# Will this change to a Trainium2 kernel pass its check?

The kernel runs 3 model parts in a row (pythia410, gru, glmedge) on the 8 cores of one Trainium2 chip. It is written with Tile and Bass and kept as a source tree under src/, which a build step joins into one file. The check builds it, runs it in the instruction-level simulator with the race detector on, and compares the outputs with a reference. The source before the change passes.

## The change

~~~diff
--- a/src/common/exchange.py
+++ b/src/common/exchange.py
@@ -18,4 +18,8 @@
         for i in range(min(self.k, self.depth)):
             turns = (self.k - i - 1) // self.depth + 1
             lane.wait((self.sent[i], inc * turns), (self.arrive[i], 16 * turns))
+def hello(tc, lanes):
+    heard, told = tc.alloc_semaphore("hello"), tc.alloc_semaphore("hello_told")
+    ins = lanes.pool.eng.remote_sem_update_broadcast(heard, told)
+    return (heard, ins.ins.remote_sem_inc()), (told, ins.ins.local_sem_inc())
 
--- /dev/null
+++ b/src/common/sections.py
@@ -0,0 +1,14 @@
+import re
+def touched(nc, before, tensors):
+    body = [i for b in nc.m.functions[0].blocks for i in b.instructions][before:]
+    names = {n for i in body for n in re.findall(r"@([\w/]+?)_set", str(i))}
+    print("NAMES", sorted(names)[:5], [t.name for t in tensors][:5], len(names))
+    return [t[:] if len(t.shape) < 2 else t[(slice(None),) * len(t.shape)] for t in tensors if t.name in names]
+def count(nc):
+    return sum(len(b.instructions) for b in nc.m.functions[0].blocks)
+def close(lanes, fin):
+    for lane in (lanes.pe, lanes.act, lanes.dve, lanes.pool, lanes.sp):
+        if lane.n:
+            lane.wait((lane.sem, lane.n))
+        lane.eng.nop().then_inc(fin, 1)
+
--- a/src/gru/loads.py
+++ b/src/gru/loads.py
@@ -1,10 +1,10 @@
 from src.common.names import P, bass
-def vectors(v, stream, i):
+def vectors(v, stream, i, pid):
     for name in ("g_m", "b_m", "b_mup", "b_o", "b_mdown"):
         v.load(stream, "g_" + name, i[name][:])
+    for g in range(3):
+        v.load(stream, f"g_b_in{g}", i["b_in"][bass.ds(pid * P + g * 1024, P)])
 def recurrent(m, stream, i, pid):
-    b = i["b_in"].rearrange("(o c) -> o c", o=1)
-    m.brow_in = [stream.load(m.brow[:, g, :], b[:, bass.ds(pid * P + g * 1024, P)]) for g in range(3)]
     m.h0_in = [stream.load(m.h0[:, 0:8, :], i["h0"].rearrange("b (k p) -> b k p", p=P)),
                stream.load(m.h0[:, 8, :], i["h0"][:, bass.ds(pid * P, P)])]
     for w, k in (("win", "w_in"), ("wbk", "w_back")):
--- a/src/gru/mlp.py
+++ b/src/gru/mlp.py
@@ -71,6 +71,6 @@
     r = act.mark(act.eng.copy(m.rows[0:n, :], out))
     bank.free = (r,)
     dst = y1d[s0 * B:s1 * B, :].rearrange("p (r c) -> p r c", c=P)
-    m.rows_in, m.rows_sent = X.rows1.gather(dst, m.rows[0:n, :], "R p c -> S p R c", r)
+    m.rows_in[s0], m.rows_sent = X.rows1.gather(dst, m.rows[0:n, :], "R p c -> S p R c", r)
     yield 0.07
 
--- a/src/gru/plan.py
+++ b/src/gru/plan.py
@@ -4,7 +4,7 @@
 def table():
     gates = [(k, (P, B), F32) for k in ("rb", "nt", "z", "u", "v", "w", "state")]
     return [("win", (P, KT, 3, P), BF16), ("wbk", (P, KT, 3, P), BF16), ("wo", (P, KT, P), BF16), ("wup", (P, KT, 2 * P), BF16),
-            ("wdn", (P, 2 * KT, P), BF16), ("brow", (1, 3, P), BF16), ("h0", (B, 9, P), BF16), ("hT", (P, STEPS + 1, KT, B), BF16),
+            ("wdn", (P, 2 * KT, P), BF16), ("bcol", (P, 3, B), BF16), ("h0", (B, 9, P), BF16), ("hT", (P, STEPS + 1, KT, B), BF16),
             ("th", (P, 2 * B), F32), ("mine", (P, 2, B), BF16), *gates, ("bup", (P, 2), F32),
             ("x1", (P, STEPS * B), F32), ("x1b", (P, P), BF16), ("xa", (P, KT, P), BF16), ("cc", (P, KT, P), BF16),
             ("sq", (P, KT, P), BF16), ("rs", (P, 3, P), F32), ("hid", (P, 2, P), BF16), ("hg", (P, CORES, 2, P), BF16),
@@ -14,5 +14,6 @@
     m = SimpleNamespace(**t)
     m.bank_free, m.sent, m.state_in, m.th_free, m.h_in = [None] * 2, [None] * 2, None, None, {}
     m.x1b_sent = m.hid_sent = m.rows_sent = m.yg_sent = None
+    m.rows_in = {}
     return m, end
 
--- a/src/gru/prepare.py
+++ b/src/gru/prepare.py
@@ -2,8 +2,12 @@
 from src.common.pe import chain, turn
 from src.common.fold import fold
 from src.gru.config import B, KT
-def state(L, m, k, ring):
+def state(L, m, v, k, ring):
     pe, dve = L.pe, L.dve
+    dve.wait(v.ready)
+    for g in range(3):
+        ins = dve.eng.tensor_copy(m.bcol[:, g, :], v.bf16(f"g_b_in{g}").to_broadcast([P, B]))
+    m.bcol_in = dve.mark(ins)
     bank = ring.take(pe)
     pe.wait(k.ready, *m.h0_in)
     out = bank.bf16(BF16, 9, B)
--- a/src/gru/steps.py
+++ b/src/gru/steps.py
@@ -2,12 +2,12 @@
 from src.gru.config import B, KT
 def drive(L, m, k, xg, xg_in, s):
     pe, bank = L.pe, m.banks[s % 2]
-    pe.wait(xg_in[s // 2], m.bank_free[s % 2], *m.brow_in, *m.win_in, k.ready)
+    pe.wait(xg_in[s // 2], m.bank_free[s % 2], m.bcol_in, *m.win_in, k.ready)
     for g in range(3):
-        out = bank.f32(4, B)[:, g, :]
-        pe.eng.matmul(out, m.brow[0:1, g, :], k.ones[0:1, 0:B], start=(g == 0), stop=False)
+        if g == 0:
+            pe.eng.matmul(bank.f32(3 * B), k.ident[:], m.bcol[:].rearrange("p g b -> p (g b)"), start=True, stop=False)
         for i in range(KT):
-            pe.eng.matmul(out, m.win[:, i, g, :], xg[:, i, s * B:(s + 1) * B], start=False, stop=False)
+            pe.eng.matmul(bank.f32(4, B)[:, g, :], m.win[:, i, g, :], xg[:, i, s * B:(s + 1) * B], start=False, stop=False)
         yield 0.3
 def step(L, m, X, s):
     pe, act, dve = L.pe, L.act, L.dve
--- a/src/main.py
+++ b/src/main.py
@@ -4,9 +4,10 @@
 from src.common import consts
 from src.common.arena import SIZE, Arena
 from src.common.banks import Ring, all_banks
-from src.common.exchange import Channel
+from src.common.exchange import Channel, hello
 from src.common.lanes import Lanes
 from src.common.names import BF16, F32, P
+from src.common.sections import close, count, touched
 from src.common.stream import Stream
 from src.common.vectors import Vectors
 from src.common.vectors import table as vector_table
@@ -35,15 +36,31 @@
         print("arena end", at, "of", SIZE)
         banks = all_banks(nc, stack)
         w.ring, w.g.banks = Ring(banks[0:6]), banks[6:8]
-        with tc.tile_critical(name="all"):
-            w.L = L = Lanes(tc)
-            w.S, w.Q = Stream(tc, L.sp, "w", 16), Stream(tc, L.act, "v", 12)
-            w.X = SimpleNamespace(**{n: Channel(tc, L, n, d) for n, d in CHANNELS.items()})
-            w.v = Vectors(w.k)
-            w.k.ready = consts.make(L, w.k)
-            schedule.everything(w)
-            for ch in vars(w.X).values():
-                ch.settle(L.pool)
-        for o, d in zip(outs, (w.y0d, w.y1d, w.y2d)):
-            nc.sync.dma_start(out=o[:, :], in_=d[:, :])
+        tensors = [r.t for r in banks] + [t for m in (w.k, w.p, w.g, w.e) for t in vars(m).values() if hasattr(t, "manual_sbuf_range")]
+        store(tc, w, outs, schedule.parts(w), tensors + [w.y0d, w.y1d, w.y2d])
+def start(tc, w):
+    w.L = L = Lanes(tc)
+    w.S, w.Q = Stream(tc, L.sp, "w", 16), Stream(tc, L.act, "v", 12)
+    w.X = SimpleNamespace(**{n: Channel(tc, L, n, d) for n, d in CHANNELS.items()})
+    w.v = Vectors(w.k)
+    w.hello = hello(tc, L)
+    w.k.ready = consts.make(L, w.k)
+def store(tc, w, outs, parts, tensors):
+    fin, more = tc.alloc_semaphore("fin"), True
+    while more:
+        done, before = {}, count(tc.nc)
+        with tc.tile_critical(done=done):
+            if not hasattr(w, "L"):
+                start(tc, w)
+            rows, marks = next(parts)
+            more = rows[-1][2] != outs[rows[-1][0]].shape[0] or rows[-1][0] != 2
+            w.L.pool.wait(*marks)
+            if not more:
+                for ch in vars(w.X).values():
+                    ch.settle(w.L.pool)
+                w.L.pool.wait(*w.hello)
+            close(w.L, fin)
+            done[fin, 5] = touched(tc.nc, before, tensors)
+        for n, first, last in rows:
+            tc.nc.sync.dma_start(out=outs[n][first:last, :], in_=(w.y0d, w.y1d, w.y2d)[n][first:last, :])
 
--- a/src/pythia410/ln.py
+++ b/src/pythia410/ln.py
@@ -1,5 +1,4 @@
 from src.common.names import ALU, BF16, P
-from src.common.norms import rsqrt
 from src.common.pe import turn
 from src.pythia410.config import EPS, KT, D
 def norm(L, m, k, ring, X, j):
@@ -12,8 +11,12 @@
     dve.wait(a)
     a = dve.mark(e.bn_aggr(m.mv[0:n, j, :], m.st[0:n, j].rearrange("p a s -> p (a s)")))
     dve.wait(a)
-    _, r = rsqrt(dve, dve, m.rs[0:n, j:j + 1], m.mv[0:n, j, 1:2], EPS, [m.sc[0:n, i, j:j + 1] for i in range(3)])
-    dve.wait(r)
+    a = dve.mark(e.tensor_scalar(m.rs[0:n, j:j + 1], m.mv[0:n, j, 1:2], EPS, None, op0=ALU.add))
+    dve.wait(a)
+    a = dve.mark(e.reciprocal(m.rs[0:n, j:j + 1], m.rs[0:n, j:j + 1]))
+    act.wait(a)
+    a = act.mark(act.eng.sqrt(m.rs[0:n, j:j + 1], m.rs[0:n, j:j + 1]))
+    dve.wait(a)
     a = dve.mark(e.tensor_scalar(m.xh[0:n, j, :], x, m.mv[0:n, j, 0:1], m.rs[0:n, j:j + 1], op0=ALU.subtract, op1=ALU.mult))
     yield 0.0
     bank = ring.take(pe)
@@ -27,6 +30,12 @@
         m.xs_in[c] = act.mark(act.eng.copy(m.xs[:, c], tx[:, :, 32 * i:32 * i + 32]))
     bank.free = (m.xs_in[c],)
     yield 0.3
+def warm(L, k, ring):
+    bank = ring.take(L.pe)
+    L.pe.wait(k.ready)
+    for _ in range(24):
+        ins = L.pe.eng.matmul(bank.f32(4, P), k.ident[:], k.ones[:].unsqueeze(1).to_broadcast([P, 4, P]), start=True, stop=True)
+    bank.free = (L.pe.mark(ins),)
 def send(m, X, c, *after):
     m.land_in[c], _ = X.xhat.gather(m.land[:, c % 3], m.xs[:, c], "R p k t -> S p R k t", m.xs_in[c], *after)
 def spread(L, m, c):
--- a/src/pythia410/plan.py
+++ b/src/pythia410/plan.py
@@ -5,7 +5,7 @@
     return [("land", (P, 3, CORES, KT, 32), BF16, (0, 3)), ("xT1", (P, KT, CH), BF16, (0, 3)), ("xT0", (P, KT, CH), BF16), ("wqkv", (P, KT, 384), BF16), ("wup", (P, KT, 512), BF16), ("xb", (P, 2, 2, CH), BF16), ("sq", (P, 2, 2, CH), BF16), ("tn", (P, 2, 2, CH), BF16)]
 def back():
     return [("bqkv", (P, 6, 64), F32), ("brow", (1, 3, P), BF16), ("bup", (P, 4), F32), ("bout", (P, 1), F32),
-            ("vecb", (P, 38), BF16), ("vec", (P, 38), F32), ("cs", (P, 2, 8, NT), BF16), ("st", (P, 2, 2, 6), F32), ("mv", (P, 2, 2), F32), ("rs", (P, 2), F32), ("sc", (P, 3, 2), F32),
+            ("vecb", (P, 38), BF16), ("vec", (P, 38), F32), ("cs", (P, 2, 8, NT), BF16), ("st", (P, 2, 2, 6), F32), ("mv", (P, 2, 2), F32), ("rs", (P, 2), F32), 
             ("fr", (P, 2, 4, 16), F32), ("m4", (P, 2, 4, 4, 8), F32), ("qb", (P, 2, 4, 64), BF16),
             ("wdn", (P, 4, D), BF16), ("wo", (P, D), BF16), ("qk", (66, 4, T), BF16), ("va", (P, NT, 2, 65), BF16),
             ("mx", (P, 2, 2, 4), F32), ("nm", (P, 2, 2), BF16), ("xs", (P, CHUNKS, KT, 32), BF16), ("pT", (P, 4, NT, P), BF16, (1, 5)), ("rc", (P, 2, 2), F32),
--- a/src/schedule.py
+++ b/src/schedule.py
@@ -11,7 +11,7 @@
 from src.gru.config import GROUPS
 from src.pythia410 import attend, loads, prepare
 from src.pythia410.down import down
-from src.pythia410.ln import norm, send, spread
+from src.pythia410.ln import norm, send, spread, warm
 from src.pythia410.qkv import qkv
 from src.pythia410.total import total
 from src.pythia410.up import up
@@ -23,29 +23,31 @@
     loads.vectors(p, Q, w.pi)
     loads.small(p, Q, w.pi)
     loads.up_weights(p, S, w.pi)
-    loads.down_weights(p, S, w.pi)
-    A, B, C = norm(L, p, k, ring, w.X, 0), norm(L, p, k, ring, w.X, 1), qkv(L, p, k, ring, 0)
+    A, B, C, U = norm(L, p, k, ring, w.X, 0), norm(L, p, k, ring, w.X, 1), qkv(L, p, k, ring, 0), up(L, p, ring, 0)
+    warm(L, k, ring)
     run(A)
     for c in range(3):
         send(p, w.X, c)
+    S.lane.wait(p.land_in[0])
+    loads.down_weights(p, S, w.pi)
     prepare.qkv(L, p, k, ring)
     prepare.angles(L, p, k, ring)
+    next(B)
+    prepare.up(L, p, ring)
     run(spread(L, p, 0))
-    next(C)
-    next(C)
-    prepare.up(L, p, ring)
-    run(C)
+    for stage in (C, C, U, C, U, C, U):
+        next(stage)
     prepare.constants(L, p, k)
-    run(spread(L, p, 1), up(L, p, ring, 0), B, attend.peaks(L, p, k, ring, 0), attend.peaks(L, p, k, ring, 1))
+    run(spread(L, p, 1), U, B, attend.peaks(L, p, k, ring, 0), attend.peaks(L, p, k, ring, 1))
 def others(w):
     L, k, v, g, e = w.L, w.k, w.v, w.g, w.e
     e_prepare.tables(L, e)
-    g_loads.vectors(v, w.S, w.gi)
+    g_loads.vectors(v, w.S, w.gi, w.pid)
     e_loads.vectors(v, w.S, w.ei)
     e_loads.angles(e, w.S, w.ei)
     yield 0.0
     v.turn(L, w.ring.take(L.pe), k.ident, k.ready)
-    yield from g_prepare.state(L, g, k, w.ring)
+    yield from g_prepare.state(L, g, v, k, w.ring)
     yield from e_prepare.rotation(L, e, k)
 def front(w, c):
     L, p, ring = w.L, w.p, w.ring
@@ -100,15 +102,15 @@
     yield from e_attend.soft(L, e, k, ring)
     yield from e_attend.mix(L, e, ring, w.X)
     yield from output(L, e, k, ring, w.X, w.pid, w.y2d)
-def everything(w):
+def parts(w):
     S, p, g, e = w.S, w.p, w.g, w.e
-    begin(w)
-    g_loads.recurrent(g, S, w.gi, w.pid)
-    loads.columns(p, S, w.pi, w.pid)
     C, G, R, K, E, M = close(w), gru_steps(w), gru_rows(w), glm_keys(w), glm(w), g_prepare.mlp(w.L, g, w.v, w.ring)
     T = late_sends(w)
     def both(c):
         return [(back(w, c), backs(c)), (front(w, c + 1), fronts(c + 1))]
+    begin(w)
+    g_loads.recurrent(g, S, w.gi, w.pid)
+    loads.columns(p, S, w.pi, w.pid)
     phase(both(0), [(others(w), (5, 8, 9, 10))])
     g_loads.mlp(g, S, w.gi)
     phase(both(1), [(C, (5, 7)), (T, (6,)), (K, (8, 15)), (G, (11, 11.2, 11.4, 12, 12.5)), (M, (14,))])
@@ -118,8 +120,12 @@
     e_loads.q_weights(e, S, w.ei, p.xT_in[4], p.xT_done[3])
     phase(both(3), [(G, (0, 0.2, 0.4, 1, 1.5)), (R, (0, 2)), (R, (4, 9, 11, 15)), (C, (5, 7)), (G, (11, 11.2, 11.4, 12, 12.5))])
     e_loads.out_weights(e, S, w.ei, p.xT_done[4])
+    yield [(0, 0, 768), (1, 0, 64)], [p.rows_in[c] for c in range(3)] + [g.rows_in[0]]
     phase([(back(w, 4), backs(4))],
           [(R, (0, 1)), (G, (0, 0.2, 0.4, 1, 1.5)), (C, (5, 6)), (E, (2, 3, 3, 3, 3, 3, 3, 3, 5, 5.5, 6, 7, 8)), (R, (4, 7, 8, 10)), (G, (8, 8.2, 8.4, 9, 9.5))])
-    phase([], [(R, (0, 1)), (E, (0, 1, 1)), (G, (2, 2, 2, 2, 2)), (C, (2.5,)), (R, (3, 4, 5, 6, 7, 8)), (E, (3, 3.5, 4, 5, 6, 7)), (C, (3.5, 6))])
+    phase([], [(R, (0, 1)), (E, (0, 1, 1)), (G, (2, 2, 2, 2, 2)), (C, (2.5,))])
+    yield [(0, 768, 1024), (1, 64, 320)], [p.rows_in[3], g.rows_in[1], g.rows_in[3]]
+    phase([], [(R, (3, 4, 5, 6, 7, 8)), (E, (3, 3.5, 4, 5, 6, 7)), (C, (3.5, 6))])
     run(C, G, K, R, E)
+    yield [(0, 1024, 1280), (1, 320, 512), (2, 0, 48)], []
 
~~~

## Review

The diff splits one critical section in src/main.py into three and adds early stores of y0d and y1d rows. What does src/main.py set up before the section, and what does CHANNELS hold?

~~~text
$ cat -n src/main.py | sed -n '1,60p'
1	from contextlib import ExitStack
2	from types import SimpleNamespace
3	from src import schedule
4	from src.common import consts
5	from src.common.arena import SIZE, Arena
6	from src.common.banks import Ring, all_banks
7	from src.common.exchange import Channel
8	from src.common.lanes import Lanes
9	from src.common.names import BF16, F32, P
10	from src.common.stream import Stream
11	from src.common.vectors import Vectors
12	from src.common.vectors import table as vector_table
13	from src.glmedge import config as e_config
14	from src.glmedge import plan as e_plan
15	from src.gru import config as g_config
16	from src.gru import plan as g_plan
17	from src.pythia410 import config as p_config
18	from src.pythia410 import plan as p_plan
19	CHANNELS = dict(xhat=5, part=2, odd=4, rows=5, state=2, x1=2, hid=2, yg=1, rows1=5, mix=1, y2=1)
20	def input_shard_spec():
21	    return p_config.spec() | g_config.spec() | e_config.spec()
22	def tile_stack_pythia410_gru_glmedge_kernel(tc, ins, outs):
23	    nc = tc.nc
24	    w = SimpleNamespace(pid=nc.partition_id())
25	    w.pi, w.gi, w.ei = ({n.removeprefix(c): a for n, a in ins.items() if n.startswith(c)} for c in (p_config.N, g_config.N, e_config.N))
26	    w.y0d, w.y1d, w.y2d = (nc.dram_tensor(f"y{n}_rows", list(o.shape), BF16) for n, o in enumerate(outs))
27	    base = -(-nc.sbuf_base // 32) * 32
28	    with nc.sbuf_tensor("arena", [P, SIZE // 2], BF16), ExitStack() as stack:
29	        A = Arena(nc, base)
30	        fixed, at = A.table("k", consts.table() + vector_table(), 0)
31	        w.k = SimpleNamespace(**fixed)
32	        w.p, _, at = p_plan.place(A, at)
33	        w.g, at = g_plan.place(A, at)
34	        w.e, at = e_plan.place(A, at)
35	        print("arena end", at, "of", SIZE)
36	        banks = all_banks(nc, stack)
37	        w.ring, w.g.banks = Ring(banks[0:6]), banks[6:8]
38	        with tc.tile_critical(name="all"):
39	            w.L = L = Lanes(tc)
40	            w.S, w.Q = Stream(tc, L.sp, "w", 16), Stream(tc, L.act, "v", 12)
41	            w.X = SimpleNamespace(**{n: Channel(tc, L, n, d) for n, d in CHANNELS.items()})
42	            w.v = Vectors(w.k)
43	            w.k.ready = consts.make(L, w.k)
44	            schedule.everything(w)
45	            for ch in vars(w.X).values():
46	                ch.settle(L.pool)
47	        for o, d in zip(outs, (w.y0d, w.y1d, w.y2d)):
48	            nc.sync.dma_start(out=o[:, :], in_=d[:, :])
~~~

src/main.py lines 38 to 48 run one section and only then three stores on nc.sync; line 19 gives channels rows and rows1 a depth of 5 and xhat 5. Following schedule.everything from line 44: which stages in src/schedule.py send rows to y0d and y1d?

~~~text
$ cat -n src/schedule.py | sed -n '14,93p'
14	from src.pythia410.ln import norm, send, spread
15	from src.pythia410.qkv import qkv
16	from src.pythia410.total import total
17	from src.pythia410.up import up
18	def begin(w):
19	    L, S, Q, k, p, ring = w.L, w.S, w.Q, w.k, w.p, w.ring
20	    loads.tokens(p, S, w.pi, w.pid, 0)
21	    loads.qkv_weights(p, S, w.pi)
22	    loads.tokens(p, S, w.pi, w.pid, 1)
23	    loads.vectors(p, Q, w.pi)
24	    loads.small(p, Q, w.pi)
25	    loads.up_weights(p, S, w.pi)
26	    loads.down_weights(p, S, w.pi)
27	    A, B, C = norm(L, p, k, ring, w.X, 0), norm(L, p, k, ring, w.X, 1), qkv(L, p, k, ring, 0)
28	    run(A)
29	    for c in range(3):
30	        send(p, w.X, c)
31	    prepare.qkv(L, p, k, ring)
32	    prepare.angles(L, p, k, ring)
33	    run(spread(L, p, 0))
34	    next(C)
35	    next(C)
36	    prepare.up(L, p, ring)
37	    run(C)
38	    prepare.constants(L, p, k)
39	    run(spread(L, p, 1), up(L, p, ring, 0), B, attend.peaks(L, p, k, ring, 0), attend.peaks(L, p, k, ring, 1))
40	def others(w):
41	    L, k, v, g, e = w.L, w.k, w.v, w.g, w.e
42	    e_prepare.tables(L, e)
43	    g_loads.vectors(v, w.S, w.gi)
44	    e_loads.vectors(v, w.S, w.ei)
45	    e_loads.angles(e, w.S, w.ei)
46	    yield 0.0
47	    v.turn(L, w.ring.take(L.pe), k.ident, k.ready)
48	    yield from g_prepare.state(L, g, k, w.ring)
49	    yield from e_prepare.rotation(L, e, k)
50	def front(w, c):
51	    L, p, ring = w.L, w.p, w.ring
52	    yield from qkv(L, p, w.k, ring, c)
53	    if c < 4:
54	        yield from spread(L, p, c + 1)
55	    yield from up(L, p, ring, c)
56	    for t in (2 * c, 2 * c + 1):
57	        yield from attend.peaks(L, p, w.k, ring, t)
58	def back(w, c):
59	    L, p, ring = w.L, w.p, w.ring
60	    for f in (attend.shift, attend.weights, attend.mix):
61	        for t in (2 * c, 2 * c + 1):
62	            yield from f(L, p, w.k, ring, t)
63	    yield from attend.turn_mix(L, p, w.k, ring, c)
64	    yield from down(L, p, ring, w.X, c)
65	def fronts(c):
66	    return 7.8 + 0.13 * (4 * c + 3)
67	def backs(c):
68	    return 5.5 + 0.23 * (4 * c + 3)
69	def late_sends(w):
70	    for c in (3, 4):
71	        send(w.p, w.X, c, w.p.recv_in[c - 3])
72	        yield 0.0
73	def close(w):
74	    for c in range(5):
75	        yield from total(w.L, w.p, w.k, w.ring, w.X, c, w.y0d)
76	def gru_steps(w):
77	    for s in range(8):
78	        yield from steps.drive(w.L, w.g, w.k, w.p.xg, w.p.xg_in, s)
79	        yield from steps.step(w.L, w.g, w.X, s)
80	def gru_rows(w):
81	    L, g, ring = w.L, w.g, w.ring
82	    for s0, s1 in GROUPS:
83	        yield from g_mlp.project(L, g, w.v, ring, w.X, w.p.odd, s0, s1)
84	        yield from g_mlp.norm(L, g, w.k, ring, s0, s1)
85	        yield from g_mlp.widen(L, g, ring, w.X, s0, s1)
86	        yield from g_mlp.narrow(L, g, w.v, w.k, ring, w.X, w.y1d, w.e.yg[:], s0, s1)
87	def glm_keys(w):
88	    for q in range(2):
89	        e_loads.keys(w.e, w.S, w.ei, q)
90	    for q in range(6):
91	        yield from e_prepare.keys(w.L, w.e, w.k, w.ring, q)
92	        if q < 4:
93	            e_loads.keys(w.e, w.S, w.ei, q + 2)
~~~

The diff changes the function everything past line 93 of src/schedule.py: what are the old phases there?

~~~text
$ cat -n src/schedule.py | sed -n '94,130p'
94	def glm(w):
95	    L, e, k, ring = w.L, w.e, w.k, w.ring
96	    yield from e_project.rms(L, e, w.v, k, ring, w.pid, w.g.yg_in)
97	    yield from e_project.project(L, e, ring)
98	    yield from e_project.rotate(L, e, k, ring)
99	    yield from e_attend.scores(L, e, k, ring)
100	    yield from e_attend.soft(L, e, k, ring)
101	    yield from e_attend.mix(L, e, ring, w.X)
102	    yield from output(L, e, k, ring, w.X, w.pid, w.y2d)
103	def everything(w):
104	    S, p, g, e = w.S, w.p, w.g, w.e
105	    begin(w)
106	    g_loads.recurrent(g, S, w.gi, w.pid)
107	    loads.columns(p, S, w.pi, w.pid)
108	    C, G, R, K, E, M = close(w), gru_steps(w), gru_rows(w), glm_keys(w), glm(w), g_prepare.mlp(w.L, g, w.v, w.ring)
109	    T = late_sends(w)
110	    def both(c):
111	        return [(back(w, c), backs(c)), (front(w, c + 1), fronts(c + 1))]
112	    phase(both(0), [(others(w), (5, 8, 9, 10))])
113	    g_loads.mlp(g, S, w.gi)
114	    phase(both(1), [(C, (5, 7)), (T, (6,)), (K, (8, 15)), (G, (11, 11.2, 11.4, 12, 12.5)), (M, (14,))])
115	    e_loads.values(e, S, w.ei)
116	    phase(both(2), [(G, (0, 0.2, 0.4, 1, 1.5)), (K, (3, 8, 13, 16)), (R, (4, 9, 11, 15)), (C, (5, 7)), (T, (6,)), (G, (11, 11.2, 11.4, 12, 12.5))])
117	    e_loads.kv_weights(e, S, w.ei)
118	    e_loads.q_weights(e, S, w.ei, p.xT_in[4], p.xT_done[3])
119	    phase(both(3), [(G, (0, 0.2, 0.4, 1, 1.5)), (R, (0, 2)), (R, (4, 9, 11, 15)), (C, (5, 7)), (G, (11, 11.2, 11.4, 12, 12.5))])
120	    e_loads.out_weights(e, S, w.ei, p.xT_done[4])
121	    phase([(back(w, 4), backs(4))],
122	          [(R, (0, 1)), (G, (0, 0.2, 0.4, 1, 1.5)), (C, (5, 6)), (E, (2, 3, 3, 3, 3, 3, 3, 3, 5, 5.5, 6, 7, 8)), (R, (4, 7, 8, 10)), (G, (8, 8.2, 8.4, 9, 9.5))])
123	    phase([], [(R, (0, 1)), (E, (0, 1, 1)), (G, (2, 2, 2, 2, 2)), (C, (2.5,)), (R, (3, 4, 5, 6, 7, 8)), (E, (3, 3.5, 4, 5, 6, 7)), (C, (3.5, 6))])
124	    run(C, G, K, R, E)
~~~

Lines 111 to 124 show that C, which is close(w) over total at line 75, is resumed twice in each of the phases at 114, 116 and 119, then twice at 122 and once at 123 before the second yield of the diff. How many yields has total, and after which one is p.rows_in[c] set?

~~~text
$ cat -n src/pythia410/total.py | sed -n '1,50p'
1	from src.common.names import ACT, ALU, BF16, CORES, P
2	from src.common.pe import turn
3	from src.pythia410.config import CH
4	def total(L, m, k, ring, X, c, y0d):
5	    pe, act, dve = L.pe, L.act, L.dve
6	    bank = ring.take(pe)
7	    s = bank.f32(CH)
8	    pe.wait(m.xc_in, m.recv_in[c])
9	    for j in range(2):
10	        pe.eng.matmul(s[:, j * P:(j + 1) * P], m.xc[:, 2 * c + j, :], k.ident[:], start=(j == 0), stop=False)
11	    for i in range(CORES):
12	        ins = pe.eng.matmul(s, k.ident[:], m.recv[:, i, :], start=False, stop=(i == CORES - 1))
13	    a = pe.mark(ins)
14	    if c < 4:
15	        dve.wait(a)
16	        o = dve.mark(dve.eng.tensor_scalar(m.odd[:, c, :], s[:, 1:CH:2], m.bout[:], None, op0=ALU.add))
17	        m.xg_in[c], m.odd_sent = X.odd.gather(m.xg[:, :, c * P:(c + 1) * P], m.odd[:, c, :], "R p t -> S p R t", o)
18	        act.wait(o)
19	    act.wait(a, m.y_read)
20	    y = act.mark(act.eng.activation(m.y0T[:], s, ACT.Identity, bias=m.bout[:]))
21	    bank.free = (y,)
22	    yield 1.1
23	    bank = ring.take(pe)
24	    pe.wait(y)
25	    out = bank.bf16(BF16, 2, P)
26	    for j in range(2):
27	        ins = turn(pe, out[:, j, :], m.y0T[:, j * P:(j + 1) * P], k.ident)
28	    m.y_read = b = pe.mark(ins)
29	    act.wait(b, m.rows_sent)
30	    r = act.mark(act.eng.copy(m.rowsT[:], out))
31	    bank.free = (r,)
32	    dst = y0d[2 * c * P:(2 * c + 2) * P, :].rearrange("(j p) (r c) -> p j r c", p=P, c=P)
33	    m.rows_in[c], m.rows_sent = X.rows.gather(dst, m.rowsT[:], "R p j c -> S p j R c", r)
34	    yield 0.13
~~~

The stores of the diff rest on the marks that Channel.gather returns and on how settle, hello and the channels count. Following the hunk in src/common/exchange.py: what do gather's marks contain, and which semaphores does each channel slot use?

~~~text
$ cat -n src/common/exchange.py | sed -n '1,40p'
1	class Channel:
2	    def __init__(self, tc, lanes, name, depth=2):
3	        self.pool, self.depth, self.k = lanes.pool, depth, 0
4	        self.arrive = [tc.alloc_semaphore(f"{name}_arrive{i}") for i in range(depth)]
5	        self.sent = [tc.alloc_semaphore(f"{name}_sent{i}") for i in range(depth)]
6	    def gather(self, dst, src, pattern, *after):
7	        return self._send(dst, src, dict(repeat=pattern), after)
8	    def swap(self, dst, src, pattern, *after):
9	        return self._send(dst, src, dict(rearrange=pattern), after)
10	    def _send(self, dst, src, how, after):
11	        g, (turn, i) = self.pool.eng, divmod(self.k, self.depth)
12	        self.k += 1
13	        self.pool.wait(*after)
14	        ins = g.remote_dma_broadcast_einops(dst, src, remote_sem=self.arrive[i], local_sem=self.sent[i], **how)
15	        return (self.arrive[i], 16 * (turn + 1)), (self.sent[i], g.remote_dma_broadcast_local_sem_inc * (turn + 1))
16	    def settle(self, lane):
17	        inc = self.pool.eng.remote_dma_broadcast_local_sem_inc
18	        for i in range(min(self.k, self.depth)):
19	            turns = (self.k - i - 1) // self.depth + 1
20	            lane.wait((self.sent[i], inc * turns), (self.arrive[i], 16 * turns))
~~~

The diff waits on rows_in marks, drops m.brow from the gru, drops sc and rsqrt from pythia410, and makes rows_in a dictionary. Over src/common: who still names rows_in, rows_sent, brow, GROUPS or h0_in, and which functions and remote_sem calls are there?

~~~text
$ grep -rnE 'rows_in|rows_sent|brow|GROUPS|h0_in|def |remote_sem|manual_sbuf_range' src/common
src/common/arena.py:5:    def __init__(self, nc, base):
src/common/arena.py:7:    def place(self, name, shape, dtype, at, life):
src/common/arena.py:16:    def at(self, name):
src/common/arena.py:18:    def table(self, prefix, rows, at, life=(0, 9)):
src/common/banks.py:3:    def __init__(self, tensor):
src/common/banks.py:5:    def f32(self, *shape):
src/common/banks.py:7:    def bf16(self, dtype, *shape):
src/common/banks.py:10:    def _view(ap, shape):
src/common/banks.py:20:    def __init__(self, banks):
src/common/banks.py:22:    def take(self, pe):
src/common/banks.py:31:def all_banks(nc, stack):
src/common/stream.py:2:    def __init__(self, tc, lane, name, depth):
src/common/stream.py:5:    def load(self, dst, src, *after):
src/common/lanes.py:2:    def __init__(self, tc, eng, name):
src/common/lanes.py:4:    def mark(self, ins):
src/common/lanes.py:12:    def wait(self, *marks):
src/common/lanes.py:18:    def __init__(self, tc, name=""):
src/common/weave.py:1:def run(*stages):
src/common/weave.py:5:def phase(mains, timed=()):
src/common/consts.py:2:def table():
src/common/consts.py:4:def make(L, k):
src/common/vectors.py:4:def table():
src/common/vectors.py:7:    def __init__(self, t):
src/common/vectors.py:9:    def load(self, stream, name, src):
src/common/vectors.py:14:    def turn(self, L, bank, ident, ready):
src/common/vectors.py:23:    def f32(self, name, k=0, n=1):
src/common/vectors.py:25:    def bf16(self, name, k=0, n=1):
src/common/fold.py:2:def fold(lane, w, gain, *after):
src/common/exchange.py:2:    def __init__(self, tc, lanes, name, depth=2):
src/common/exchange.py:6:    def gather(self, dst, src, pattern, *after):
src/common/exchange.py:8:    def swap(self, dst, src, pattern, *after):
src/common/exchange.py:10:    def _send(self, dst, src, how, after):
src/common/exchange.py:14:        ins = g.remote_dma_broadcast_einops(dst, src, remote_sem=self.arrive[i], local_sem=self.sent[i], **how)
src/common/exchange.py:16:    def settle(self, lane):
src/common/pe.py:1:def chain(pe, out, pairs, first=True, last=True):
src/common/pe.py:5:def turn(pe, out, in_, ident):
src/common/norms.py:3:def rsqrt(dve, lane, out, v, eps, s):
~~~

total.py has two yields and sets rows_in[c] before the second, at line 33; the exchange.py lines 10 to 20 give each slot 16 arrivals a turn, and the grep in src/common listed functions, not the other readers. The diff passes a dictionary done to tile_critical and keys every part with fin at 5: where does the library declare tile_critical with done=, and alloc_semaphore?

~~~text
$ grep -rnE 'tile_critical|def remote_sem_update_broadcast|done\b.*(dict|sem|items|wait)|def alloc_semaphore|def remote_sem_inc' lib/concourse
(library or docs, not printed)
~~~

The grep pointed to lib/concourse/tile_rust.pyi, lines 734 for alloc_semaphore and 849 for tile_critical with done=. Docs may state the contract at more length. Which doc lines say what done= means when one semaphore serves several sections, and what it needs of the listed tensors?

~~~text
$ grep -rnE 'done=|done\[|`done`' docs
(library or docs, not printed)
~~~

Does the declaration at line 849 of tile_rust.pyi say whether the semaphore of a section with done= is reset?

~~~text
$ cat -n lib/concourse/tile_rust.pyi | sed -n '845,924p'
(library or docs, not printed)
~~~

The declaration at line 849 of tile_rust.pyi says nothing of resets. The docs grep pointed to docs/trainium-docs/programming-models/02-tile.md, lines 118 to 160, and line 147 says that the values count from the entry of a section, which answers fin at 5 in each part. What does this page ask about left-out and listed tensors, and about increments of a listed semaphore?

~~~text
$ cat -n docs/trainium-docs/programming-models/02-tile.md | sed -n '116,178p'
(library or docs, not printed)
~~~

Line 160 of the page keeps the drains, with a warning, where done= lacks a tensor written in the context or placed by alloc_sbuf_tensor_at, among other cases, and line 163 stops the compile when something listed that is no tile lies on bytes of a pool, or of a tensor to which it is no alias. The diff adds three g_b_in columns, a broadcast of k.ones and manual_sbuf_range. What do consts.py and arena.py in src/common say of k.ones and of how the tensors are placed?

~~~text
$ grep -rnE '(arena|vectors|consts)|ones|alloc|manual|SBTensor|name|self\.(at|n|t|seen|cols|where|ready)\b|for .*memset|return|F32|BF16\)' src/common
src/common/arena.py:2:from src.common.names import BYTES, P
src/common/arena.py:7:    def place(self, name, shape, dtype, at, life):
src/common/arena.py:10:            raise ValueError(f"{name}: bytes {at} to {at + size} of {SIZE}")
src/common/arena.py:13:                raise ValueError(f"{name} and {other} share bytes in one phase")
src/common/arena.py:14:        self.regions.append((name, at, at + size, life))
src/common/arena.py:15:        return self.nc.alloc_sbuf_tensor_at(name, [P, *shape[1:]] if shape[0] == P else list(shape), dtype, offset=self.base + at)
src/common/arena.py:16:    def at(self, name):
src/common/arena.py:17:        return next(lo for other, lo, _, _ in self.regions if other == name)
src/common/arena.py:20:        for name, shape, dtype, *own in rows:
src/common/arena.py:21:            out[name] = self.place(f"{prefix}_{name}", shape, dtype, at, own[0] if own else life)
src/common/arena.py:23:        return out, at
src/common/banks.py:1:from src.common.names import F32, P
src/common/banks.py:4:        self.t, self.free = tensor, ()
src/common/banks.py:6:        return self._view(self.t[:, :], shape)
src/common/banks.py:8:        return self._view(self.t[:, :].bitcast(dtype), shape)
src/common/banks.py:16:            return ap
src/common/banks.py:17:        names = " ".join(f"d{i}" for i in range(len(shape)))
src/common/banks.py:18:        return ap.rearrange(f"p ({names}) -> p {names}", **{f"d{i}": k for i, k in enumerate(shape)})
src/common/banks.py:29:                return bank
src/common/banks.py:32:    return [Bank(stack.enter_context(nc.psum_tensor(f"bank{k}", [P, 512], F32))) for k in range(8)]
src/common/stream.py:2:    def __init__(self, tc, lane, name, depth):
src/common/stream.py:4:        self.sems = [tc.alloc_semaphore(f"{name}{i}") for i in range(depth)]
src/common/stream.py:12:        return self.sems[i], 16 * (turn + 1)
src/common/names.py:3:F32, BF16, I32 = mybir.dt.float32, mybir.dt.bfloat16, mybir.dt.int32
src/common/names.py:8:BYTES = {F32: 4, BF16: 2, I32: 4}
src/common/lanes.py:2:    def __init__(self, tc, eng, name):
src/common/lanes.py:3:        self.eng, self.sem, self.n, self.seen, self.last = eng, tc.alloc_semaphore(f"lane_{name}"), 0, {}, -1
src/common/lanes.py:5:        at = int(ins.ins.name.split("-")[1])
src/common/lanes.py:7:            raise ValueError(f"{ins.ins.name} is marked behind I-{self.last}")
src/common/lanes.py:10:        self.n += 1
src/common/lanes.py:11:        return self.sem, self.n
src/common/lanes.py:14:            if self.seen.get(sem.num, 0) < n:
src/common/lanes.py:16:                self.seen[sem.num] = n
src/common/lanes.py:18:    def __init__(self, tc, name=""):
src/common/lanes.py:21:            setattr(self, k, Lane(tc, eng, name + k))
src/common/consts.py:1:from src.common.names import ALU, BF16, FAR, P
src/common/consts.py:3:    return [("ident", (P, P), BF16), ("ones", (P, P), BF16), ("avg", (P, P), BF16), ("mask", (P, 2, P), BF16)]
src/common/consts.py:8:    g.memset(k.ones[:], 1.0)
src/common/consts.py:14:    return pool.mark(ins)
src/common/vectors.py:1:from src.common.names import BF16, F32, P
(67 lines in all)
~~~

The diff resumes C, which is qkv, four times with next and then leaves it out of the run of line 39, where the old code ran it to its end at line 37. How many yields has qkv, does any work stand behind the fourth, and does it hold a bank of the ring across a yield?

~~~text
$ cat -n src/pythia410/qkv.py | sed -n '1,60p'
1	from src.common.names import ALU, BF16, P
2	from src.common.pe import chain, turn
3	from src.pythia410.config import KT
4	from src.pythia410.rope import rope
5	def qkv(L, m, k, ring, c):
6	    pe, act, dve = L.pe, L.act, L.dve
7	    add, ready = dve.eng.tensor_tensor, []
8	    for j in range(2):
9	        t = 2 * c + j
10	        bank = ring.take(pe)
11	        pe.wait(m.xT_in[c], m.wqkv_ready)
12	        m.wqkv_done = a = pe.mark(chain(pe, bank.f32(384), [(m.xT[c % 2][:, i, j * P:(j + 1) * P], m.wqkv[:, i, :]) for i in range(KT)]))
13	        s = bank.f32(6, 64)
14	        dve.wait(a, m.qb_free[j], m.bqkv_in)
15	        r = dve.mark(add(m.fr[:, j], s[:, 0:4, 0:16], m.bqkv[:, 0:4, 0:16], op=ALU.add))
16	        q = dve.mark(add(m.qb[:, j, :, 16:64], s[:, 0:4, 16:64], m.bqkv[:, 0:4, 16:64], op=ALU.add))
17	        m.v_in[t] = dve.mark(add(m.va[:, t, :, 0:64], s[:, 4:6, :], m.bqkv[:, 4:6, :], op=ALU.add))
18	        bank.free = (m.v_in[t],)
19	        ready.append((q, rope(L.pool, m, t, j, r)))
20	        yield 1.5
21	    for j in range(2):
22	        t = 2 * c + j
23	        bank = ring.take(pe)
24	        pe.wait(*ready[j])
25	        tq = bank.bf16(BF16, 4, P)
26	        for i in range(4):
27	            ins = turn(pe, tq[0:64, i, :], m.qb[:, j, i, :], k.ident)
28	        m.qb_free[j] = b = pe.mark(ins)
29	        act.wait(b)
30	        m.qk_in[t] = act.mark(act.eng.copy(m.qk[0:64, :, t * P:(t + 1) * P], tq[0:64]))
31	        bank.free = (m.qk_in[t],)
32	        yield 0.25
~~~

qkv has four yields, at lines 20 and 32 inside two loops of two, with nothing behind the last one and each bank freed before its yield, so four resumptions run it whole. Not opened and so still open: the column capacity in src/common/vectors.py, up.py, and the yields of the gru mlp.

## Verdict

1. The change cuts the section into three, each with fin at 5 in done=, stores finished rows early, moves loads and stages, and replaces brow by bcol.
2. fin: values count from entry, and this core's increment of a listed semaphore waits until the section before has its full count (02-tile.md 147, 157), so 5 serves three times. The lane semaphores are not listed and keep counting.
3. y0d store against arrivals: before, settle covered all sends. total.py line 33 sets rows_in[c] before its second yield. schedule.py lines 114, 116 and 119 resume C twice each, giving chunks 0 to 2, the 768 rows; line 122 gives chunk 3. Depth 5 at main.py line 19 gives each of five sends its own slot (exchange.py 10 to 15), so no other increment meets these waits.
4. y1d: R is resumed ten times before the first yield (lines 116 and 119) and eighteen times by the second (lines 121 to 123). With six yields a group the marks exist; mlp.py and GROUPS were not read, so this stays open.
5. qkv: four yields, nothing behind the last, banks freed; closed. The three resumptions of up rest on up.py, open.
6. Overlapping placed tensors are named aliases of alloc_sbuf_tensor_at (arena.py 15, page 154), so listing them is likely not refused.
7. Three more vector columns: capacity open; the broadcast of k.ones fits, as it is P by P (consts.py 3). The risk that weighs most is an early store, and item 3 closes it for y0d.

Forecast: passes.

## The check

~~~text
tile_stack_pythia410_gru_glmedge.py: 39 modules, 1267 lines
Relative error of output 0 in the simulator: 3.752e-03
Relative error of output 1 in the simulator: 5.029e-03
Relative error of output 2 in the simulator: 5.997e-03
1 passed
~~~

## What the pass rests on

The check passed with relative errors of 3.752e-03, 5.029e-03 and 5.997e-03, and it does not say why. The marks in rows_in carry the arrivals of the rows. Does any line of src other than the yields of src/schedule.py and the pool wait of src/main.py read or wait for rows_in?

~~~text
$ grep -rnE 'rows_in|pool\.wait|marks' src
src/main.py:55:            rows, marks = next(parts)
src/main.py:57:            w.L.pool.wait(*marks)
src/main.py:61:                w.L.pool.wait(*w.hello)
src/gru/mlp.py:74:    m.rows_in[s0], m.rows_sent = X.rows1.gather(dst, m.rows[0:n, :], "R p c -> S p R c", r)
src/gru/plan.py:17:    m.rows_in = {}
src/schedule.py:123:    yield [(0, 0, 768), (1, 0, 64)], [p.rows_in[c] for c in range(3)] + [g.rows_in[0]]
src/schedule.py:127:    yield [(0, 768, 1024), (1, 64, 320)], [p.rows_in[3], g.rows_in[1], g.rows_in[3]]
src/common/lanes.py:12:    def wait(self, *marks):
src/common/lanes.py:13:        for sem, n in filter(None, marks):
src/common/consts.py:7:    marks = [pool.mark(g.memset(k.ident[:], 0.0)), pool.mark(g.memset(k.mask[:], 0.0))]
src/common/consts.py:10:    pool.wait(*marks)
src/common/vectors.py:8:        self.t, self.at, self.n, self.marks = t, {}, 0, []
src/common/vectors.py:11:        self.marks.append(stream.load(self.t.rows[self.n:self.n + n, :], src.rearrange("(k p) -> k p", p=P)))
src/common/vectors.py:16:        pe.wait(ready, *self.marks)
src/common/exchange.py:13:        self.pool.wait(*after)
src/pythia410/total.py:33:    m.rows_in[c], m.rows_sent = X.rows.gather(dst, m.rowsT[:], "R p j c -> S p j R c", r)
src/pythia410/rope.py:6:    pool.wait(ready, m.cs_in)
src/pythia410/rope.py:10:    pool.wait(x)
src/pythia410/plan.py:27:    m.part_in, m.part_sent, m.mix_in, m.recv_in, m.y_read, m.rows_sent, m.xg_in, m.rows_in = {}, None, {}, {}, None, None, {}, {}
src/pythia410/prepare.py:8:    L.pool.wait(k.ready, a)
src/pythia410/prepare.py:9:    L.pool.wait(L.pool.mark(g.memset(m.qk[64:66, 2:4, :], 1.0)))
src/pythia410/prepare.py:12:    L.pool.wait(m.ones_in)
src/glmedge/prepare.py:8:    pool.wait(*a, m.cs_clear)
src/glmedge/prepare.py:11:    pool.wait(m.swap_in)
src/glmedge/prepare.py:12:    pool.wait(pool.mark(g.memset(m.sel[:], 1.0)))
src/glmedge/prepare.py:13:    pool.wait(pool.mark(g.affine_select(m.sel[:], m.sel[:], pattern=[[-G, B]], compare_op=ALU.is_ge, fill=0.0, base=0, channel_multiplier=1)))
src/glmedge/prepare.py:15:    pool.wait(m.sel_in)
~~~

The grep over src shows rows_in set at mlp.py line 74 and total.py line 33, given empty dictionaries in the two plan.py files, handed over at schedule.py lines 123 and 127, and waited for as marks at main.py line 57 only. This trial asks whether the early stores of rows are safe without that wait.

src/main.py line 57 makes the Pool lane wait for the arrivals of the rows before close adds its share of fin. If done= lists y0d and y1d under fin at 5, a store behind the section that needs the body's accesses to them waits for fin at 5 (02-tile.md 153), but the lane semaphores that close waits for do not count transfers in flight. Without line 57 the four early stores can read rows of y0d and y1d that other cores are still writing.

~~~diff
--- a/src/main.py
+++ b/src/main.py
@@ -54,7 +54,6 @@
                 start(tc, w)
             rows, marks = next(parts)
             more = rows[-1][2] != outs[rows[-1][0]].shape[0] or rows[-1][0] != 2
-            w.L.pool.wait(*marks)
             if not more:
                 for ch in vars(w.X).values():
                     ch.settle(w.L.pool)
~~~

Data race: the build likely succeeds and the race detector likely reports RaceCondition on y0_rows or y1_rows, between a remote row transfer and one of the four early stores.

~~~text
tile_stack_pythia410_gru_glmedge.py: 39 modules, 1266 lines
E   concourse.bass_interp.WorkerRaceCondition: Worker process crashed during simulation: 1 (exit code 1), 2 (exit code 1), 3 (exit code 1), 4 (exit code 1), 5 (exit code 1), 6 (exit code 1), 7 (exit code 1), 8 (exit code 1)
E   Worker 1 raised bass_rust.RaceCondition: Multi-core race on y0_rows: prior op issued by core 0, current op issued by core 0 (detected on core 0)
E   READ(y0_rows) without proper synchronization with prior op WRITE(y0_rows) that updates rows_arrive0 to 2, but this READ only waited on rows_arrive0 >= 0. The current op is SDMA packets on HWDGE queue of SP (qSPDynamicHW) engines 0,1,2,3,4,5,6,7,8,9,10,11,12,13,14,15 (#50 on engine 0).
E   Prior Instruction I-1111 :  PL RemoteDMABroadcastHostgenTriggerAnt wait:S[lane_act]>=39 out=[dt.bfloat16@y0_rows_set:[[1, 1], [1, 262144]]] in=[dt.bfloat16@timed_kernel/p_rowsT_146_set:[[256, 128], [1, 256]]] contiguous_bytes=256 remote_sem=157 remote_sem_name=rows_arrive0 local_sem_update=SyncUpdate(sync_type='semaphore', id=162, ant_name='rows_sent0', update_mode='sem-add-imm', update_value=16, update_reg=None) src_stride_d=0 src_stride_i=262144 src_stride_j=256 dst_stride_s=256 dst_stride_i=2048 dst_stride_j=262144 dim_i=128 dim_j=2 dst_shared=False cce=0 cce_dtype=0 replica_group_size=8 port_peer_only=False  layer=timed_kernel
E   Current Instruction I-2669 :  SP DMACopy wait:S[Pool_sequencer_88]>=3 out=[dt.bfloat16@out_0_set:[[24576, 32], [1, 24576]]] in=[dt.bfloat16@y0_rows_set:[[24576, 32], [1, 24576]]] queue=qSPDynamicHW mode=Copy oob_is_err=True cce_op=AluOpType.bypass single_packet=False ant_dge_precooked=False  update:S[DMAHW0_88]+=16 layer=timed_kernel
E   Prior WRITE AP: PhysicalAccessPattern(ap=[[131072, 2], [1024, 128], [1, 128]], offset=0, dtype=dt.bfloat16, dynamic_ap_info=None, memref='y0_rows', memsetref='y0_rows_set', shape_register=None, bass_ap=None)
E   Current READ AP: PhysicalAccessPattern(ap=[[24576, 32], [1, 24576]], offset=0, dtype=dt.bfloat16, dynamic_ap_info=None, memref='y0_rows', memsetref='y0_rows_set', shape_register=None, bass_ap=None)
E   Shadow view of prior WRITE:706
E   Shadow view of current READ:1304
E   Prior Instruction Traceback:
E     File "test_sim_stack_pythia410_gru_glmedge.py", line 1161, in test_tile_stack_pythia410_gru_glmedge
E       _rtest()
E     File "test_sim_stack_pythia410_gru_glmedge.py", line 867, in test_tile_stack_pythia410_gru_glmedge
E       _ret = tile_stack_pythia410_gru_glmedge_kernel(tc, ins, outs)
E     File "src/main.py:40, in tile_stack_pythia410_gru_glmedge_kernel
E       store(tc, w, outs, schedule__parts(w), tensors + [w.y0d, w.y1d, w.y2d])
E     File "src/main.py:55, in store
E       rows, marks = next(parts)
E     File "src/schedule.py:116, in schedule__parts
E       common_weave__phase(both(1), [(C, (5, 7)), (T, (6,)), (K, (8, 15)), (G, (11, 11.2, 11.4, 12, 12.5)), (M, (14,))])
E     File "src/common/weave.py:10, in common_weave__phase
E       clock += next(due.pop(0)[2], 0.0)
E     File "src/schedule.py:77, in schedule__close
E       yield from pythia410_total__total(w.L, w.p, w.k, w.ring, w.X, c, w.y0d)
E     File "src/pythia410/total.py:33, in pythia410_total__total
E       m.rows_in[c], m.rows_sent = X.rows.gather(dst, m.rowsT[:], "R p j c -> S p j R c", r)
E     File "src/common/exchange.py:7, in gather
E       return self._send(dst, src, dict(repeat=pattern), after)
E     File "src/common/exchange.py:14, in _send
E       ins = g.remote_dma_broadcast_einops(dst, src, remote_sem=self.arrive[i], local_sem=self.sent[i], **how)
E     File "concourse/bass.py", line 830, in remote_dma_broadcast_einops
E   Current Instruction Traceback:
E     File "test_sim_stack_pythia410_gru_glmedge.py", line 1161, in test_tile_stack_pythia410_gru_glmedge
E       _rtest()
E     File "test_sim_stack_pythia410_gru_glmedge.py", line 867, in test_tile_stack_pythia410_gru_glmedge
E       _ret = tile_stack_pythia410_gru_glmedge_kernel(tc, ins, outs)
E     File "src/main.py:40, in tile_stack_pythia410_gru_glmedge_kernel
E       store(tc, w, outs, schedule__parts(w), tensors + [w.y0d, w.y1d, w.y2d])
E     File "src/main.py:64, in store
E       tc.nc.sync.dma_start(out=outs[n][first:last, :], in_=(w.y0d, w.y1d, w.y2d)[n][first:last, :])
E   caused by RuntimeError: in instruction I-2669: OpDebugInfo(OpDebugInfoData { op_name: None, tensorizer_id: None, filename: Some("tile_stack_pythia410_gru_glmedge.py"), lineno: Some(1266), bass_funcname: Some("store"), kernel_name: Some("test_tile_stack_pythia410_gru_glmedge:timed_kernel"), 
E   (The other workers' errors are in this exception's `raised`, and on stderr.)
1 failed
~~~

## Why

In src/main.py, line 57 makes the Pool lane wait, in the first two sections, for the marks that schedule.py yields; for y0d these hold rows_arrive0 to rows_arrive2, then rows_arrive3. With line 57 removed, all 8 workers crashed, and worker 1 reported a RaceCondition on y0_rows: the store, then at line 64, had waited only for rows_arrive0 >= 0, while the write from total.py line 33 updates it to 2. That run removed the waits for y0d and y1d together, so it does not isolate those for y1d, nor does it test the rest of the change. In these runs, stores of gathered rows passed behind a Pool wait for their arrivals, by settle or by marks, and the check reported a race on y0_rows when the early stores lost that wait.

Read before the verdict: src/main.py:1-60, src/schedule.py:14-93, src/schedule.py:94-130, src/pythia410/total.py:1-50, src/common/exchange.py:1-40, lib/concourse/tile_rust.pyi:845-924, docs/trainium-docs/programming-models/02-tile.md:116-178, src/pythia410/qkv.py:1-60.
